# Will this change to a Trainium2 kernel pass its check?

The kernel runs 3 model parts in a row (siglip, confl, internlm) on the 8 cores of one Trainium2 chip. It is written with Tile and Bass and kept as a source tree under src/, which a build step joins into one file. The check builds it, runs it in the instruction-level simulator with the race detector on, and compares the outputs with a reference. The source before the change passes.

## The change

~~~diff
--- a/src/internlm/cache.py
+++ b/src/internlm/cache.py
@@ -4,13 +4,12 @@
     past = e.ins["internlm_k_past"].rearrange("b o s e -> (b o s) e")
     for c in chunks:
         e.stream.whole((e.il.KT[c], past[c * 1024 : c * 1024 + 1024, :].rearrange("(p j) e -> p j e", j=RUN)))
-def turn_keys(e, chunks, on_act=False):
+def turn_keys(e, chunks):
     nc, A = e.nc, e.A
     pe, dv, ac = sems(e, "pe", "dv", "ac")
     for c in chunks:
         kt, bank = e.il.KT[c], 6 + c % 2
-        by_act = on_act or c % 2
-        who = ac if by_act else dv
+        who = ac if c % 2 else dv
         with e.tc.tile_critical(done={(pe, 1): aps(e.c.ident_b) + banks(e, bank), (who, 1): [kt[:], *banks(e, bank)]}):
             ps = A.bf(bank, 8, 128)
             for j in range(RUN):
@@ -18,7 +17,7 @@
             op.then_inc(pe, 1)
             dst = kt[:].rearrange("p b (j a) -> p j b a", j=RUN)
             src = ps.rearrange("p j (b a) -> p j b a", b=8)
-            if by_act:
+            if c % 2:
                 nc.scalar.wait_ge(pe, 1)
                 nc.scalar.copy(dst, src).then_inc(ac, 1)
             else:
--- a/src/internlm/qkv.py
+++ b/src/internlm/qkv.py
@@ -1,14 +1,17 @@
 from concourse import mybir
 from src.common.order import aps, banks, sems, table
 OP, AF, AX = mybir.AluOpType, mybir.ActivationFunctionType, mybir.AxisListType
-def merge(e, blocks):
-    nc, s, (dv,) = e.nc, e.il, sems(e, "dv")
-    n = len(blocks)
-    with e.tc.tile_critical(done={(dv, 2 * n): aps(s.wqkv, s.cols, s.tmp, *[s.w[k] for k in blocks])}):
-        for i, k in enumerate(blocks):
-            tmp = s.tmp[:, i % 2, :]
-            nc.vector.tensor_scalar(tmp, s.wqkv[:, 8 + k, :], s.cols[:, 8 + k : 9 + k], None, op0=OP.mult).then_inc(dv, 1)
-            nc.vector.wait_ge(dv, 2 * i + 1)
+def merge(e):
+    nc, s = e.nc, e.il
+    dv, ac = sems(e, "dv", "ac")
+    done = {(ac, 8): aps(s.wqkv, s.cols, s.tmp), (dv, 8): aps(s.wqkv, s.cols, s.tmp, *s.w)}
+    with e.tc.tile_critical(done=done):
+        for k in range(8):
+            tmp = s.tmp[:, k % 2, :]
+            if k >= 2:
+                nc.scalar.wait_ge(dv, k - 1)
+            nc.scalar.activation(tmp, s.wqkv[:, 8 + k, :], AF.Copy, scale=s.cols[:, 8 + k : 9 + k]).then_inc(ac, 1)
+            nc.vector.wait_ge(ac, k + 1)
             nc.vector.scalar_tensor_tensor(s.w[k][:], s.wqkv[:, k, :], s.cols[:, k : k + 1], tmp, op0=OP.mult, op1=OP.add).then_inc(dv, 1)
 def qkv(e):
     nc, s, A, z = e.nc, e.il, e.A, e.cf.zall
--- a/src/schedule.py
+++ b/src/schedule.py
@@ -76,16 +76,14 @@
     e.stream.after(e.cf.hall1)
     il_load.weights_qkv(e)
     cf_ffn.second(e)
-    cache.turn_keys(e, range(8, 15), on_act=True)
-    il_qkv.merge(e, range(0, 4))
+    cache.turn_keys(e, range(8, 16))
     cf_ffn.total(e)
     e.stream.after(e.cf.recv2)
     sg_ffn.store(e)
     cf_out.output(e)
     cf_out.turned(e)
-    il_qkv.merge(e, range(4, 8))
-    cache.turn_keys(e, range(15, 16))
-    keep_warm(e, 5, 9)
+    il_qkv.merge(e)
+    keep_warm(e, 5, 12)
 def internlm(e):
     il_qkv.qkv(e)
     cf_out.send(e)
~~~

## Review

The change moves the multiply in merge from the vector engine to the scalar engine. This look asks what order schedule.py gives the phases up to line 80.

~~~text
$ cat -n src/schedule.py | sed -n '1,80p'
1	from src.common import consts
2	from src.common.order import keep_warm
3	from src.confl import attn as cf_attn, conv, ffn as cf_ffn, load as cf_load, out as cf_out, proj as cf_proj, qkv as cf_qkv
4	from src.internlm import attn as il_attn, cache, load as il_load, out as il_out, qkv as il_qkv
5	from src.siglip import attn as sg_attn, ffn as sg_ffn, load as sg_load, norm_in, proj as sg_proj, qkv as sg_qkv
6	def siglip(e):
7	    sg_load.first(e)
8	    e.pid_dve, e.pid_pool = e.nc.vector.partition_id(), e.nc.gpsimd.partition_id()
9	    keep_warm(e, 5, 14)
10	    norm_in.norm_in(e)
11	    sg_load.vectors(e)
12	    sg_load.weights(e)
13	    cf_load.rows(e)
14	    il_load.rows(e)
15	    consts.edges(e)
16	    cf_load.weights_ffn1(e)
17	    sg_qkv.qkv(e)
18	    sg_attn.attention(e)
19	    sg_proj.residual_in(e)
20	    sg_ffn.prepare(e)
21	    keep_warm(e, 6, 18)
22	    e.stream.after(e.sg.mixr)
23	    cache.load_keys(e, range(0, 8))
24	    sg_proj.project(e)
25	    cf_load.vectors(e)
26	    il_load.vectors(e)
27	    cf_load.rotary(e)
28	    cf_ffn.prepare(e, "f1", e.cf.f1up, 6)
29	    e.stream.after(e.sg.hall1)
30	    cf_load.weights_qkv(e)
31	    cache.load_values(e, range(0, 2))
32	    cf_load.diagonals(e, range(0, 1))
33	    keep_warm(e, 7, 6)
34	    sg_ffn.up(e)
35	    cf_load.diagonals(e, range(1, 2))
36	    sg_ffn.down(e)
37	    cf_qkv.prepare(e)
38	    keep_warm(e, 6, 5)
39	    sg_ffn.total(e)
40	def confl(e):
41	    cf_ffn.norm_first(e)
42	    cf_load.diagonals(e, range(2, 5))
43	    keep_warm(e, 7, 22)
44	    e.stream.after(e.cf.hall1)
45	    cf_load.weights_out(e)
46	    il_load.angles(e)
47	    cf_ffn.first(e)
48	    cf_load.diagonals(e, range(5, 8))
49	    keep_warm(e, 6, 8)
50	    cf_ffn.total(e)
51	    cf_qkv.normed(e)
52	    cf_qkv.halo(e)
53	    keep_warm(e, 7, 12)
54	    e.stream.after(e.cf.hall1)
55	    cf_load.weights_pw1(e, 0)
56	    cf_load.weights_pw1(e, 1)
57	    cf_load.weights_pw2(e)
58	    cf_qkv.qkv(e)
59	    cf_attn.attention(e)
60	    cf_proj.window(e)
61	    cache.turn_keys(e, range(0, 3))
62	    keep_warm(e, 5, 4)
63	    cf_proj.project(e)
64	    e.stream.after(e.cf.mixr)
65	    cf_load.weights_ffn2(e)
66	    cache.load_keys(e, range(8, 16))
67	    conv.gate(e)
68	    cache.load_values(e, range(2, 4))
69	    cf_ffn.prepare(e, "f2", e.cf.f2up, 0)
70	    conv.taps(e)
71	    conv.finish(e)
72	    cf_ffn.norm_second(e)
73	    cache.turn_keys(e, range(3, 8))
74	    sg_ffn.turned(e)
75	    sg_ffn.send(e)
76	    e.stream.after(e.cf.hall1)
77	    il_load.weights_qkv(e)
78	    cf_ffn.second(e)
79	    cache.turn_keys(e, range(8, 15), on_act=True)
80	    il_qkv.merge(e, range(0, 4))
~~~

The order of phases up to line 80 is printed. This look asks what semaphores and tiles merge and the following qkv use, as the source before the change has them.

~~~text
$ cat -n src/internlm/qkv.py | sed -n '1,75p'
1	from concourse import mybir
2	from src.common.order import aps, banks, sems, table
3	OP, AF, AX = mybir.AluOpType, mybir.ActivationFunctionType, mybir.AxisListType
4	def merge(e, blocks):
5	    nc, s, (dv,) = e.nc, e.il, sems(e, "dv")
6	    n = len(blocks)
7	    with e.tc.tile_critical(done={(dv, 2 * n): aps(s.wqkv, s.cols, s.tmp, *[s.w[k] for k in blocks])}):
8	        for i, k in enumerate(blocks):
9	            tmp = s.tmp[:, i % 2, :]
10	            nc.vector.tensor_scalar(tmp, s.wqkv[:, 8 + k, :], s.cols[:, 8 + k : 9 + k], None, op0=OP.mult).then_inc(dv, 1)
11	            nc.vector.wait_ge(dv, 2 * i + 1)
12	            nc.vector.scalar_tensor_tensor(s.w[k][:], s.wqkv[:, k, :], s.cols[:, k : k + 1], tmp, op0=OP.mult, op1=OP.add).then_inc(dv, 1)
13	def qkv(e):
14	    nc, s, A, z = e.nc, e.il, e.A, e.cf.zall
15	    pe, dv, ac = sems(e, "pe", "dv", "ac")
16	    new, rs = s.small[:, 8:10], s.small[:, 0:1]
17	    done = {
18	        (pe, 4): aps(s.z, s.sq, *s.w, s.qr, e.c.ones_b, e.c.ident_f) + banks(e, 0, 1, 2, 3), (dv, 1): aps(z),
19	        (ac, 3): aps(s.z, s.sq, s.vb, e.c.eps, s.small) + banks(e, 1, 2), (ac, 4): aps(e.c.scrap),
20	        (dv, 7): aps(s.qT, s.t2, s.cos, s.sin) + banks(e, 0, 3), (dv, 9): aps(s.z, s.qr, s.t1, s.small),
21	    }
22	    with e.tc.tile_critical(done=done):
23	        nc.vector.tensor_copy(s.z[:].rearrange("p k (r t) -> p k r t", r=2), z[:].rearrange("p r (k t) -> p k r t", k=8)).then_inc(dv, 1)
24	        nc.scalar.wait_ge(dv, 1)
25	        nc.scalar.activation(s.sq[:], s.z[:], AF.Square).then_inc(ac, 1)
26	        nc.tensor.wait_ge(dv, 1)
27	        for bank, a, b in ((0, 0, 384), (2, 0, 0), (1, 384, 512)):
28	            if bank == 2:
29	                nc.tensor.wait_ge(ac, 1)
30	            for k in range(8):
31	                if bank == 2:
32	                    op = nc.tensor.matmul(A.f32(2, 1), lhsT=s.sq[:, k, :], rhs=e.c.ones_b[:, 0:1], start=k == 0, stop=k == 7)
33	                else:
34	                    op = nc.tensor.matmul(A.f32(bank, b - a), lhsT=s.z[:, k, :], rhs=s.w[k][:, a:b], start=k == 0, stop=k == 7)
35	            op.then_inc(pe, 1)
36	        nc.scalar.wait_ge(pe, 2)
37	        nc.scalar.activation(rs, A.f32(2, 1), AF.Sqrt, bias=e.c.eps[:, 0:1], scale=1.0 / 1024).then_inc(ac, 1)
38	        nc.vector.wait_ge(ac, 2)
39	        nc.vector.reciprocal(rs, rs).then_inc(dv, 1)
40	        nc.vector.wait_ge(dv, 2)
41	        nc.scalar.wait_ge(dv, 2)
42	        nc.scalar.wait_ge(pe, 3)
43	        nc.scalar.activation(s.vb[:], A.f32(1, 128), AF.Copy, scale=rs).then_inc(ac, 1)
44	        table(e, AF.Exp).then_inc(ac, 1)
45	        raw = A.f32(0, 6, 64)
46	        t1, t2, qr = (x[:].rearrange("p n (c f) -> p n c f", c=2) for x in (s.t1, s.t2, s.qr))
47	        for t, tab in ((s.t1, s.cos), (s.t2, s.sin)):
48	            halves, six = t[:].rearrange("p n (c f) -> p (n c) f", c=2), tab[:].unsqueeze(1).to_broadcast([128, 6, 64])
49	            nc.vector.scalar_tensor_tensor(halves, raw, rs, six, op0=OP.mult, op1=OP.mult).then_inc(dv, 1)
50	        nc.vector.wait_ge(dv, 4)
51	        nc.vector.tensor_tensor(qr[:, :, 0, :], t1[:, :, 0, :], t2[:, :, 1, :], OP.subtract).then_inc(dv, 1)
52	        nc.vector.tensor_tensor(qr[:, :, 1, :], t1[:, :, 1, :], t2[:, :, 0, :], OP.add).then_inc(dv, 1)
53	        nc.tensor.wait_ge(dv, 6)
54	        for g in range(2):
55	            op = nc.tensor.transpose(A.f32(3, 2, 128)[:, g, :], s.qr[:, g, :], e.c.ident_f[:])
56	        op.then_inc(pe, 1)
57	        nc.vector.wait_ge(pe, 4)
58	        nc.vector.tensor_copy(s.qT[:], A.f32(3, 2, 128)).then_inc(dv, 1)
59	        nc.vector.tensor_tensor(s.t1[:, 0:2, :], s.qr[:, 0:2, :], s.qr[:, 2:3, :].to_broadcast([128, 2, 128]), OP.mult).then_inc(dv, 1)
60	        nc.vector.wait_ge(dv, 8)
61	        nc.vector.tensor_reduce(new, s.t1[:, 0:2, :], axis=AX.X, op=OP.add).then_inc(dv, 1)
~~~

The diff shows merge names dv and ac with counts of 8. Open hazards: reuse of tmp, placement of wqkv, cols, tmp and w, stale counts on ac, queue order. This look asks which files make up the source tree, so that memory placement can be followed.

~~~text
$ wc -l src/*
    1 src/NAME
  206 src/build.py
   48 src/common/arena.py
   96 src/common/attn.py
   45 src/common/consts.py
   60 src/common/exchange.py
   74 src/common/ffn.py
   23 src/common/fold.py
   97 src/common/norm.py
   27 src/common/order.py
   67 src/common/proj.py
   27 src/common/stream.py
   33 src/confl/attn.py
   13 src/confl/config.py
   67 src/confl/conv.py
   36 src/confl/ffn.py
   60 src/confl/load.py
   18 src/confl/out.py
   72 src/confl/plan.py
   19 src/confl/proj.py
   62 src/confl/qkv.py
   69 src/internlm/attn.py
   29 src/internlm/cache.py
    6 src/internlm/config.py
   14 src/internlm/load.py
   26 src/internlm/out.py
   33 src/internlm/plan.py
   61 src/internlm/qkv.py
   37 src/main.py
  102 src/schedule.py
   48 src/siglip/attn.py
    7 src/siglip/config.py
   27 src/siglip/ffn.py
   27 src/siglip/load.py
   47 src/siglip/norm_in.py
   41 src/siglip/plan.py
   14 src/siglip/proj.py
   31 src/siglip/qkv.py
 1770 total
~~~

The listing showed internlm/plan.py with 33 lines. Which offsets do wqkv, cols, KT, tmp and the other internlm tiles, w among them, have?

~~~text
$ cat -n src/internlm/plan.py | sed -n '1,33p'
1	from src.common.arena import ACT, BF, CONST, F32, KT, MID, W_A, W_B, W_C
2	PLAN = {
3	    "rows": (MID + 11520, [128, 128], BF),
4	    "cols": (CONST + 5952, [128, 16], F32),
5	    "cos": (CONST + 1824, [128, 64], BF),
6	    "sin": (CONST + 1952, [128, 64], BF),
7	    "wqkv": (W_A + 32768, [128, 16, 512], BF),
8	    "wo": (W_C + 16384, [128, 16, 256], BF),
9	    **{f"KT{c}": (KT + 2048 * c, [128, 8, 128], BF) for c in range(16)},
10	    **{f"V{c}": (W_A + 8192 * c, [128, 32, 128], BF) for c in range(4)},
11	    "z": (ACT, [128, 8, 128], BF),
12	    "sq": (ACT + 2048, [128, 8, 128], BF),
13	    "small": (ACT + 4096, [128, 128], F32),
14	    "qr": (ACT + 8704, [128, 3, 128], F32),
15	    "t1": (ACT + 10240, [128, 3, 128], F32),
16	    "t2": (ACT + 11776, [128, 3, 128], F32),
17	    "vb": (ACT + 13824, [128, 128], BF),
18	    "qT": (ACT + 14080, [128, 2, 128], BF),
19	    "st": (ACT + 14592, [128, 2, 128], F32),
20	    "pf": (ACT + 15616, [128, 2, 128], F32),
21	    "pb": (ACT + 16640, [128, 2, 128], BF),
22	    "PT": (ACT + 17152, [128, 2, 128], BF),
23	    "pdiag": (ACT + 17664, [128, 2, 128], BF),
24	    "mixT": (ACT + 18176, [128, 256], BF),
25	    "mall": (ACT + 18688, [128, 8, 256], BF),
26	    "xres": (ACT + 22784, [128, 256], BF),
27	    "own": (ACT + 23296, [128, 2, 128], BF),
28	    "y2": (ACT + 24832, [128, 256], BF),
29	    "yall": (W_B + 4096, [128, 8, 256], BF),
30	    **{f"w{k}": (W_B + 8192 + 1024 * k, [128, 512], BF) for k in range(8)},
31	    "tmp": (MID + 25600, [128, 2, 512], F32),
32	}
33	ARRIVALS = ("mall", "yall")
~~~

The listing showed confl/plan.py with 72 lines, which holds confl tiles that may share addresses with tmp, wqkv and w. Which offsets do the confl tiles take?

~~~text
$ cat -n src/confl/plan.py | sed -n '1,72p'
1	from src.common.arena import ACT, BF, CONST, F32, MID, W_A, W_B, W_C
2	from src.confl.config import K, W, WW
3	PLAN = {
4	    "rows": (MID + 8448, [128, 128], BF),
5	    "rows2": (W_C + 22528, [128, 128], BF),
6	    "rows3": (MID + 8704, [128, 128], BF),
7	    "cst": (MID + 8960, [128, 2, 4, 32], BF),
8	    "rep": (MID + 9472, [128, 2, 4, 128], BF),
9	    "cols": (CONST + 2432, [128, 128], F32),
10	    "cols2": (CONST + 2944, [128, 36], F32),
11	    "b16": (CONST + 5664, [128, 128], BF),
12	    "taps": (CONST + 3104, [128, 120], F32),
13	    "cos": (CONST + 3584, [128, 512], BF),
14	    "sin": (CONST + 4608, [128, 512], BF),
15	    "f1up": (W_B, [128, K, 512], BF),
16	    "f1down": (W_B + 8192, [128, 4, 1024], BF),
17	    "wqkv": (W_C, [128, K, 384], BF),
18	    "wo": (W_C + 6144, [128, K, 1024], BF),
19	    "pw1a": (W_A + 16384, [128, 4, 2048], BF),
20	    "pw1b": (W_A + 32768, [128, 4, 2048], BF),
21	    "pw2": (W_B, [128, K, 1024], BF),
22	    "f2up": (W_C, [128, K, 512], BF),
23	    "f2down": (W_C + 8192, [128, 4, 1024], BF),
24	    **{f"diag{k}": (MID + 3840 * k, [128, 15, 128], BF) for k in range(8)},
25	    "xf": (ACT, [128, K, W], F32),
26	    "xb": (ACT + 2048, [128, K, W], F32),
27	    "cen": (ACT + 4096, [128, K, WW], F32),
28	    "sq": (ACT + 6592, [128, K, WW], BF),
29	    "h0": (ACT + 7840, [128, 4, W], BF),
30	    "h1": (ACT + 8352, [128, 4, W], BF),
31	    "hall0": (ACT + 9216, [128, 8, 4 * W], BF),
32	    "hall1": (ACT + 13312, [128, 8, 4 * W], BF),
33	    **{f"hid{m}": (ACT + 22528 + 1024 * m, [128, 512], BF) for m in range(4)},
34	    "rall": (ACT + 18432, [128, 8, W], F32),
35	    "xm": (ACT + 50432, [128, K, W], BF),
36	    "cb": (ACT + 51456, [128, K, W], BF),
37	    **{f"send{i}": (ACT + 27648 + 3072 * i, [128, 8, 192 if i < 2 else 128], BF) for i in range(3)},
38	    **{f"recv{i}": (ACT + 36864 + 3072 * i, [128, 8, 192 if i < 2 else 128], BF) for i in range(3)},
39	    "hs": (ACT + 17408, [128, K, 14], F32),
40	    "halo": (ACT + 22528, [128, 10, K, 14], F32),
41	    "qraw": (ACT + 27648, [128, 2, 512], BF),
42	    "k": (ACT + 29696, [128, 512], BF),
43	    "q0": (ACT + 30720, [128, 512], BF),
44	    "q1": (ACT + 48416, [128, 512], BF),
45	    "t1": (ACT + 31744, [128, 2, 512], BF),
46	    "t2": (ACT + 36864, [128, 2, 512], BF),
47	    "v": (ACT + 40960, [128, 4, 2, 65], BF),
48	    "P": (ACT + 4096, [128, 3, 512], BF),
49	    "small": (ACT + 20928, [128, 64], F32),
50	    "PT": (ACT + 31744, [128, 2, 4, 526], BF),
51	    "mixs": (ACT + 42016, [78, 8, 128], BF),
52	    "vT": (ACT + 44064, [128, 512], BF),
53	    "mixr": (ACT + 45088, [78, 8, 128], BF),
54	    "mixT": (ACT + 21184, [128, K, WW], BF),
55	    "xw": (ACT + 31744, [128, K, WW], F32),
56	    "xa": (ACT + 34240, [128, K, WW], F32),
57	    "sig": (ACT + 36736, [128, K, WW], F32),
58	    "u": (ACT + 39232, [128, K, WW], BF),
59	    "cv": (ACT + 27648, [128, K, W], F32),
60	    "hn0": (ACT + 29696, [128, 4, W], BF),
61	    "hn1": (ACT + 30208, [128, 4, W], BF),
62	    "us": (ACT + 40480, [128, K, W], BF),
63	    "xaw": (ACT + 22528, [128, K, WW], BF),
64	    "cbw": (ACT + 23776, [128, K, WW], BF),
65	    "hw0": (ACT + 25024, [128, 4, WW], BF),
66	    "hw1": (ACT + 25664, [128, 4, WW], BF),
67	    "yT": (ACT + 25600, [128, K, W], BF),
68	    "yn": (ACT + 48416, [128, 512], BF),
69	    "zall": (MID, [128, 2, K * W], BF),
70	    "yall": (MID + 8192, [128, 8, 512], BF),
71	}
72	ARRIVALS = ("mixr", "hall0", "hall1", "rall", "recv0", "recv1", "recv2", "halo", "zall", "yall")
~~~

The plan puts w at W_B+8192, tmp at MID+25600; w shares bytes with confl pw2 and f1down, tmp with diag6. Which docs page states the done rules?

~~~text
$ grep -rnE 'done=|done\b.*semaphore|tile_critical' docs
(library or docs, not printed)
~~~

Confl plan lines show diag6 ending past tmp's start, zall at MID and yall at MID+8192. Siglip tiles are not yet placed. Which siglip tiles take addresses in MID, W_A, W_B or KT?

~~~text
$ cat -n src/siglip/plan.py | sed -n '1,41p'
1	from src.common.arena import ACT, BF, CONST, F32, MID, W_A, W_B
2	from src.siglip.config import K, W
3	PLAN = {
4	    "rows": (MID + 8192, [128, 128], BF),
5	    "cols": (CONST + 1824, [128, 72], F32),
6	    "b16": (CONST + 5920, [128, 9], BF),
7	    "wqkv": (W_A, [128, K, 432], BF),
8	    "wo": (W_A + 7776, [128, K, 1152], BF),
9	    "wup": (W_A + 28512, [128, K, 538], BF),
10	    "wdown": (W_A + 38208, [128, 5, 1152], BF),
11	    **{f"xin{t}": (ACT + 2304 * t, [128, 1152], BF) for t in range(4)},
12	    "xn": (ACT + 9216, [128, 4, 1152], BF),
13	    "hT": (ACT + 18432, [128, K, 512], BF),
14	    "qk": (ACT + 27648, [128, 4, 512], BF),
15	    "v": (ACT + 31744, [128, 4, 2, 73], BF),
16	    "P": (ACT + 32928, [128, 3, 512], BF),
17	    "PT": (ACT + 36000, [128, 2, 4, 512], BF),
18	    "small": (ACT + 44192, [128, 80], F32),
19	    "mixs": (ACT + 44512, [64, 8, 144], BF),
20	    "mixr": (ACT + 46816, [64, 8, 144], BF),
21	    "xo": (ACT + 49120, [64, 1152], BF),
22	    "mixT": (ACT, [128, K, W], BF),
23	    "ga16": (ACT + 51424, [128, 2, K], BF),
24	    "ga": (ACT + 51488, [128, 2, K], F32),
25	    "x1": (ACT + 1152, [128, K, W], F32),
26	    "xb": (ACT + 3456, [128, K, W], F32),
27	    "rall": (ACT + 5760, [128, 8, W], F32),
28	    "sq": (ACT + 8064, [128, K, W], BF),
29	    "hall0": (ACT + 9216, [128, 8, 4 * W], BF),
30	    "hall1": (ACT + 13312, [128, 8, 5 * W], BF),
31	    "h0": (ACT + 18432, [128, 4, W], BF),
32	    "h1": (ACT + 18944, [128, 5, W], BF),
33	    **{f"hid{m}": (ACT + 19584 + 1024 * m, [128, 512], BF) for m in range(5)},
34	    "xm": (ACT + 24704, [128, K, W], BF),
35	    **{f"send{i}": (ACT + 27648 + 3072 * i, [128, 8, 192], BF) for i in range(3)},
36	    **{f"recv{i}": (ACT + 36864 + 3072 * i, [128, 8, 192], BF) for i in range(3)},
37	    "yT": (ACT + 47264, [128, K, W], BF),
38	    "yn": (W_B, [128, 576], BF),
39	    "yall": (MID + 16384, [128, 8, 576], BF),
40	}
41	ARRIVALS = ("mixr", "hall0", "hall1", "rall", "recv0", "recv1", "recv2", "yall")
~~~

The grep pointed to docs programming-models/02-tile.md lines 118 to 160 on critical sections and done. Plans give siglip yall from MID+16384, before tmp. What do those lines require of entry waits and listed tensors?

~~~text
$ cat -n docs/trainium-docs/programming-models/02-tile.md | sed -n '116,176p'
(library or docs, not printed)
~~~

02-tile.md lines 118 to 176 say that for a section with done= Tile holds a body instruction back until earlier work on what it accesses is done, orders at the section's edges the accesses to tensors that alloc_sbuf_tensor_at placed on shared bytes under different names, and raises the body's own wait_ge on a listed semaphore by the count which that semaphore has when the section begins. How does cache.py order keys and values, before the change, in full?

~~~text
$ cat -n src/internlm/cache.py | sed -n '1,29p'
1	from src.common.order import aps, banks, sems
2	CHUNKS, RUN = 16, 8
3	def load_keys(e, chunks):
4	    past = e.ins["internlm_k_past"].rearrange("b o s e -> (b o s) e")
5	    for c in chunks:
6	        e.stream.whole((e.il.KT[c], past[c * 1024 : c * 1024 + 1024, :].rearrange("(p j) e -> p j e", j=RUN)))
7	def turn_keys(e, chunks, on_act=False):
8	    nc, A = e.nc, e.A
9	    pe, dv, ac = sems(e, "pe", "dv", "ac")
10	    for c in chunks:
11	        kt, bank = e.il.KT[c], 6 + c % 2
12	        by_act = on_act or c % 2
13	        who = ac if by_act else dv
14	        with e.tc.tile_critical(done={(pe, 1): aps(e.c.ident_b) + banks(e, bank), (who, 1): [kt[:], *banks(e, bank)]}):
15	            ps = A.bf(bank, 8, 128)
16	            for j in range(RUN):
17	                op = nc.tensor.transpose(ps[:, j, :], kt[:, j, :], e.c.ident_b[:])
18	            op.then_inc(pe, 1)
19	            dst = kt[:].rearrange("p b (j a) -> p j b a", j=RUN)
20	            src = ps.rearrange("p j (b a) -> p j b a", b=8)
21	            if by_act:
22	                nc.scalar.wait_ge(pe, 1)
23	                nc.scalar.copy(dst, src).then_inc(ac, 1)
24	            else:
25	                nc.vector.wait_ge(pe, 1)
26	                nc.vector.tensor_copy(dst, src).then_inc(dv, 1)
27	def load_values(e, chunks):
28	    past = e.ins["internlm_v_past"].rearrange("b o s e -> s (b o) e")
29	    e.stream.whole(*[(e.il.V[c], past[:, c * 32 : c * 32 + 32, :]) for c in chunks])
~~~

The cache.py lines list in each turn's done its kt and bank 6 + c % 2, so the turns share two banks. The plans place tmp and w over older tiles. How does main.py set up Tile, fixed placement and any limit on reordering?

~~~text
$ cat -n src/main.py | sed -n '1,37p'
1	from src.common import consts, order
2	from src.common.arena import Arena
3	from src.common.exchange import Exchange
4	from src.common.stream import Stream
5	from src.confl.config import SHARDS as CF_SHARDS
6	from src.confl.plan import ARRIVALS as CF_ARRIVALS, PLAN as CF_PLAN
7	from src.internlm.config import SHARDS as IL_SHARDS
8	from src.internlm.plan import ARRIVALS as IL_ARRIVALS, PLAN as IL_PLAN
9	from src.schedule import run
10	from src.siglip.config import SHARDS as SG_SHARDS
11	from src.siglip.plan import ARRIVALS as SG_ARRIVALS, PLAN as SG_PLAN
12	ALL = ("core_a", "core_b", "hbm")
13	TRANSFERS = 38
14	class Env:
15	    def __init__(self, tc, ins, outs):
16	        self.tc, self.nc, self.ins, self.outs = tc, tc.nc, ins, outs
17	        self.A = Arena(tc.nc)
18	        self.c = self.A.place_all(consts.PLAN)
19	        self.sg = self.A.place_all(SG_PLAN, "sg_")
20	        self.cf = self.A.place_all(CF_PLAN, "cf_")
21	        self.il = self.A.place_all(IL_PLAN, "il_")
22	        self.sem = order.allocate(tc)
23	        self.stream = Stream(tc)
24	    def arrivals(self):
25	        layers = ((self.sg, SG_ARRIVALS), (self.cf, CF_ARRIVALS), (self.il, IL_ARRIVALS))
26	        return [getattr(tensors, n)[:] for tensors, names in layers for n in names]
27	def input_shard_spec():
28	    shards = {**SG_SHARDS, **CF_SHARDS, **IL_SHARDS}
29	    return {k: tuple(ALL if d else None for d in dims) for k, dims in shards.items()}
30	def tile_stack_siglip_confl_internlm_kernel(tc, ins, outs):
31	    e = Env(tc, ins, outs)
32	    with tc.manual_schedule():
33	        consts.build(e)
34	        with tc.collective(replica_groups=[list(range(8))], shared_outs=e.arrivals(), sems=TRANSFERS) as cc:
35	            e.X = Exchange(tc, cc)
36	            run(e)
37	            assert e.X.used == TRANSFERS, e.X.used
~~~

The main.py lines show fixed placement and manual_schedule. The printed increments in cache.py and qkv.py match vector with dv and scalar with ac. How does load.py order wqkv and cols?

~~~text
$ cat -n src/internlm/load.py | sed -n '1,14p'
1	from src.common import consts
2	from src.common.stream import blocks
3	def rows(e):
4	    e.stream.rows(e.il.rows, [(e.ins["internlm_g_a"][:], 16, 128)])
5	def vectors(e):
6	    consts.columns(e, 6, e.il.cols, e.il.rows, 16)
7	def angles(e):
8	    s = e.il
9	    e.stream.whole(*[(t, e.ins["internlm_" + n][:, :].to_broadcast([128, 64])) for n, t in (("cos", s.cos), ("sin", s.sin))])
10	def weights_qkv(e):
11	    s, i = e.il, e.ins
12	    e.stream.load(s.wqkv, [(s.wqkv[:, :, a : a + w], blocks(i["internlm_w_" + n])) for n, a, w in (("q", 0, 256), ("k", 256, 128), ("v", 384, 128))])
13	def weights_out(e):
14	    e.stream.whole((e.il.wo, blocks(e.ins["internlm_w_o"])))
~~~

load.py line 12 loads wqkv before both old merges. Does the check on the changed kernel pass?

## Verdict

1. The change puts the multiply of merge on scalar, runs all eight blocks after cf_out.turned, and turns even keys 8 to 14 on vector and key 15 earlier.
2. Reuse of tmp: vector alone did both steps before. Now scalar, from k = 2, waits for dv k-1, which is the end of the read of block k-2; vector waits for ac k+1 before each read. Scalar has no wait on dv in blocks 0 and 1, and each other wait of the body names an increment written before it, so these waits form no cycle.
3. Counts: the body adds eight to ac and eight to dv, as done lists. The Tile page says that with done= the count of a listed semaphore at entry is added to the body's own wait_ge.
4. Memory: w covers W_B+8192 to W_B+16384. tmp starts at MID+25600, where sg yall ends (16384 + 8*576*2), and ends at MID+29696. Older tiles such as diag6, diag7 and pw2 share bytes with tmp or w; the Tile page says that at section edges Tile orders accesses to tensors that alloc_sbuf_tensor_at placed on shared bytes under different names.
5. Keys: cache.py waits for pe before the copy and lists kt and bank under the engine that copies. KT15 is loaded at schedule line 66, before its new turn.
6. Order: main.py uses manual_schedule, and the moved waits name earlier work only.
7. The heaviest risk is the two-engine ring on tmp; step 2 closes it. Copy with a column scale already stands at qkv.py line 43.

Forecast: passes.

## The check

~~~text
tile_stack_siglip_confl_internlm.py: 36 modules, 1601 lines
Relative error of output 0 in the simulator: 3.685e-03
Relative error of output 1 in the simulator: 5.426e-03
Relative error of output 2 in the simulator: 6.665e-03
1 passed
~~~

## What the pass rests on

The changed kernel passed, with relative errors from 3.685e-03 to 6.665e-03, so the waits on tmp held or were not needed. What does the check report when the scalar engine's wait on dv before it overwrites tmp is taken away?

In merge, tmp has two halves and block k writes half k % 2 on the scalar engine. The wait for dv k-1 guards the overwrite: it holds scalar until vector has finished block k-2, which reads the same half. Without it, vector still waits for ac k+1 before each read, but nothing holds scalar back, so from block 2 on its write to tmp is unordered with vector's read. The race detector should report a RaceCondition on the internlm tmp tile; no wait becomes unreachable, so no deadlock should occur.

~~~diff
--- a/src/internlm/qkv.py
+++ b/src/internlm/qkv.py
@@ -8,8 +8,6 @@
     with e.tc.tile_critical(done=done):
         for k in range(8):
             tmp = s.tmp[:, k % 2, :]
-            if k >= 2:
-                nc.scalar.wait_ge(dv, k - 1)
             nc.scalar.activation(tmp, s.wqkv[:, 8 + k, :], AF.Copy, scale=s.cols[:, 8 + k : 9 + k]).then_inc(ac, 1)
             nc.vector.wait_ge(ac, k + 1)
             nc.vector.scalar_tensor_tensor(s.w[k][:], s.wqkv[:, k, :], s.cols[:, k : k + 1], tmp, op0=OP.mult, op1=OP.add).then_inc(dv, 1)
~~~

Data race: the simulator's race detector should stop with RaceCondition on il_tmp, between the scalar activation's write in merge and the vector scalar_tensor_tensor's read of the same half.

~~~text
tile_stack_siglip_confl_internlm.py: 36 modules, 1599 lines
E   concourse.bass_interp.WorkerRaceCondition: Worker process crashed during simulation: 2 (exit code 1), 3 (exit code 1), 4 (exit code 1), 5 (exit code 1), 6 (exit code 1), 7 (exit code 1), 8 (exit code 1)
E   Worker 2 raised bass_rust.RaceCondition: Single-core race (core 1)
E   WRITE(timed_kernel/il_tmp_285) without proper synchronization with prior op READ(timed_kernel/il_tmp_285) which is DVE instruction #385, but this WRITE is only synchronized with DVE instructions through #384.
E   Prior Instruction I-3990 : DVE TensorScalarPtr wait:S[dv]>=210 out=[dt.bfloat16@timed_kernel/il_w0_277_set:[[512, 128], [1, 512]]] in=[dt.bfloat16@timed_kernel/il_wqkv_236_set:[[8192, 128], [1, 512]], dt.float32@timed_kernel/il_cols_233_set:[[16, 128], [1, 1]], dt.float32@timed_kernel/il_tmp_285_set:[[1024, 128], [1, 512]]] op0=AluOpType.mult reverse0=False op1=AluOpType.add reverse1=False apply_transpose=False is_tensor_scalar_addr=False is_scalar_tensor_tensor=True is_tensor_tensor_scan=False negate_second_output=False  update:S[dv]++1 layer=timed_kernel
E   Current Instruction I-3994 : ACT Activation out=[dt.float32@timed_kernel/il_tmp_285_set:[[1024, 128], [1, 512]]] in=[dt.bfloat16@timed_kernel/il_wqkv_236_set+5120:[[8192, 128], [1, 512]], 0, dt.float32@timed_kernel/il_cols_233_set+10:[[16, 128], [1, 1]], 0] func=ActivationFunctionType.Copy  update:S[ac]++1 layer=timed_kernel
E   Prior READ AP: PhysicalAccessPattern(ap=[[1024, 128], [1, 512]], offset=0, dtype=dt.float32, dynamic_ap_info=None, memref='timed_kernel/il_tmp_285', memsetref='timed_kernel/il_tmp_285_set', shape_register=None, bass_ap=None)
E   Current WRITE AP: PhysicalAccessPattern(ap=[[1024, 128], [1, 512]], offset=0, dtype=dt.float32, dynamic_ap_info=None, memref='timed_kernel/il_tmp_285', memsetref='timed_kernel/il_tmp_285_set', shape_register=None, bass_ap=None)
E   Shadow view of prior READ:2385
E   Shadow view of current WRITE:2385
E   Prior Instruction Traceback:
E     File "test_sim_stack_siglip_confl_internlm.py", line 1161, in test_tile_stack_siglip_confl_internlm
E       _rtest()
E     File "test_sim_stack_siglip_confl_internlm.py", line 867, in test_tile_stack_siglip_confl_internlm
E       _ret = tile_stack_siglip_confl_internlm_kernel(tc, ins, outs)
E     File "src/main.py:36, in tile_stack_siglip_confl_internlm_kernel
E       schedule__run(e)
E     File "src/schedule.py:99, in schedule__run
E       schedule__confl(e)
E     File "src/schedule.py:85, in schedule__confl
E       internlm_qkv__merge(e)
E     File "src/internlm/qkv.py:13, in internlm_qkv__merge
E       nc.vector.scalar_tensor_tensor(s.w[k][:], s.wqkv[:, k, :], s.cols[:, k : k + 1], tmp, op0=internlm_qkv__OP.mult, op1=internlm_qkv__OP.add).then_inc(dv, 1)
E   Current Instruction Traceback:
E     File "test_sim_stack_siglip_confl_internlm.py", line 1161, in test_tile_stack_siglip_confl_internlm
E       _rtest()
E     File "test_sim_stack_siglip_confl_internlm.py", line 867, in test_tile_stack_siglip_confl_internlm
E       _ret = tile_stack_siglip_confl_internlm_kernel(tc, ins, outs)
E     File "src/main.py:36, in tile_stack_siglip_confl_internlm_kernel
E       schedule__run(e)
E     File "src/schedule.py:99, in schedule__run
E       schedule__confl(e)
E     File "src/schedule.py:85, in schedule__confl
E       internlm_qkv__merge(e)
E     File "src/internlm/qkv.py:11, in internlm_qkv__merge
E       nc.scalar.activation(tmp, s.wqkv[:, 8 + k, :], internlm_qkv__AF.Copy, scale=s.cols[:, 8 + k : 9 + k]).then_inc(ac, 1)
E   caused by RuntimeError: in instruction I-3994: OpDebugInfo(OpDebugInfoData { op_name: None, tensorizer_id: None, filename: Some("tile_stack_siglip_confl_internlm.py"), lineno: Some(1159), bass_funcname: Some("internlm_qkv__merge"), kernel_name: Some("test_tile_stack_siglip_confl_internlm:timed_kernel"), 
E   (The other workers' errors are in this exception's `raised`, and on stderr.)
1 failed
~~~

## Why

In the changed src/internlm/qkv.py the scalar engine writes each half of tmp and the vector engine reads it. In the body, the vector read of block k stands behind a wait for ac k+1. From block 2 on, the scalar write stands behind a wait for dv k-1, the increment of the read of block k-2, which used the same half. This version passed. With the dv wait removed, worker 2 (core 1) raised RaceCondition: the scalar write to il_tmp for block 2 was not synchronized with the vector read that produced il_w0. The runs do not isolate the ac wait or the moved key turns.

Within one merge section, the versions that passed put each overwrite of a tmp half behind a wait whose count covers the previous read of that half; the version without that wait failed.

Read before the verdict: src/schedule.py:1-80, src/internlm/qkv.py:1-75, src/internlm/plan.py:1-33, src/confl/plan.py:1-72, src/siglip/plan.py:1-41, docs/trainium-docs/programming-models/02-tile.md:116-176, src/internlm/cache.py:1-29, src/main.py:1-37, src/internlm/load.py:1-14.
